# Will this change to a Trainium2 kernel pass its check?

The kernel runs 3 model parts in a row (gpt2xl, stablelm, starcoder3) on the 8 cores of one Trainium2 chip. It is written with Tile and Bass and kept as a source tree under src/, which a build step joins into one file. The check builds it, runs it in the instruction-level simulator with the race detector on, and compares the outputs with a reference. The source before the change passes.

## The change

~~~diff
--- a/src/schedule.py
+++ b/src/schedule.py
@@ -111,13 +111,12 @@
     with section(m, "rows3") as s:
         m.act.tick(m.nc.scalar.activation(m.warm, m.minus_half, mybir.ActivationFunctionType.Exp))
         s.last(m.act, m.warm, m.minus_half)
-        for n in range(2):
+        for n in range(4):
             down2.chunk(m, s, 1, n, m.bank[4 + n])
         mark = enter3.rows(m, s, m.bank[0:4])
         m.sp.wait(mark)
         ready = enter3.centre(m, s, mark)
-        for n in range(2, 4):
-            down2.chunk(m, s, 1, n, m.bank[4 + n])
+        warm.keep(m, s, m.bank[7], 10)
     exchanges.store_y0(m, 1)
     return ready
 def starcoder3(m, x):
@@ -135,17 +134,18 @@
         turned = rotary3.key(m, s)
         views, marks = scores3.past_scores(m, s, rotary3.query(m, s, m.bank[0]), past)
         new_mark = scores3.new_scores(m, s, rotary3.key_columns(m, s, m.bank[4], turned), new)
-        warm.keep(m, s, m.bank[7], 2)
+        down2.finish(m, s, 0, m.bank[5])
+        down2.finish(m, s, 1, m.bank[6])
         mark = scores3.minus_max(m, s, views, marks, new_mark, new, past, m.bank[0])
         warm.keep(m, s, m.bank[7], 2)
         marks = scores3.exponentials(m, s, views, mark, new, past)
-        warm.keep(m, s, m.bank[7], 3)
+        down2.finish(m, s, 2, m.bank[6])
+        down2.finish(m, s, 3, m.bank[7])
         values3.run(m, s, marks, m.bank[4], m.bank[5])
     values3.gather(m, x)
-    with section(m, "finish2") as s:
-        down2.finish(m, s, m.bank[0:4])
-        warm.keep(m, s, m.bank[7], 7)
     down2.send(m, x)
+    with section(m, "wait3") as s:
+        warm.keep(m, s, m.bank[7], 16)
     down2.store(m)
     with section(m, "output3") as s:
         output3.run(m, s, m.bank[6])
--- a/src/stablelm/down.py
+++ b/src/stablelm/down.py
@@ -18,18 +18,18 @@
     for n in range(2) if not j else (2,):
         out = m.recv2[0][:, 1024 * n:1024 * n + 1024] if not j else m.recv2[1]
         x.scatter(out, m.part2[n], "R (S a) n -> S (R a) n")
-def finish(m, s, banks):
-    y = m.y0[OWN, :]
-    for bank, (a, size) in zip(banks, c.CHUNKS):
-        ps = bank.f32[OWN, 0:size]
-        pairs = [(rows_of(m, 16 * j, 32), m.recv2[j][:, a:a + size]) for j in range(2)]
-        m.dve.wait(gemm.chain(m, s, ps, bank, pairs))
-        cut = min(size, c.DIN - a)
-        mark = m.dve.tick(m.nc.vector.tensor_tensor(m.y1[OWN, a:a + cut], ps[:, 0:cut], y[:, a:a + cut], ALU.add))
-        if cut < size:
-            mark = m.dve.tick(m.nc.vector.tensor_tensor(m.y1[OWN, a + cut:a + size], ps[:, cut:size], y[:, 0:size - cut], ALU.add))
-        bank.freed = (mark,)
-        s.last(m.dve, bank.f32, m.y1, m.y0)
+def finish(m, s, n, bank):
+    nc, a, y, one = m.nc, 512 * n, m.y0[OWN, :], m.ident[OWN, OWN]
+    ps, cut = bank.f32[OWN, :], min(512, c.DIN - 512 * n)
+    m.pe.wait(*bank.freed)
+    for j in range(2):
+        nc.tensor.matmul(ps, rows_of(m, 16 * j, 32), m.recv2[j][:, a:a + 512], start=not j, stop=False)
+    if cut < 512:
+        nc.tensor.matmul(ps[:, cut:512], one, y[:, 0:512 - cut], start=False, stop=False)
+    m.act.wait(m.pe.tick(nc.tensor.matmul(ps[:, 0:cut], one, y[:, a:a + cut], start=False, stop=True)))
+    bank.freed = (m.act.tick(nc.scalar.copy(m.y1[OWN, a:a + 512], ps)),)
+    s.last(m.pe, bank.f32, m.pick, m.ident, m.y0, *m.recv2)
+    s.last(m.act, bank.f32, m.y1)
 def send(m, x):
     x.gather(m.y1all, m.y1[OWN, :], "R (j a) n -> S (j R a) n", j=2)
 def store(m):
~~~

## Review

The change moves two chunks of down2 ahead of enter3.rows, and splits down2.finish into four calls in the attention section. What does src/schedule.py do around these lines: which sections, banks and waits stand there before the change?

~~~text
$ cat -n src/schedule.py | sed -n '75,154p'
75	        mark = finish.run(m, s, (0, 1), low, c2.STATS, enter2.statistics(m, s))
76	        centred[0] = enter2.centre(m, s, mark)
77	    block(m, x, 3, low, sums)
78	    with section(m, "turn2") as s:
79	        enter2.turn(m, s, centred[0], m.bank[0])
80	    enter2.gather(m, x)
81	    enter3.gather_residual(m, x)
82	    exchanges.send_y0(m, x, 0)
83	    block(m, x, 4, high)
84	    exchanges.store_y0(m, 0)
85	    block(m, x, 5, low)
86	def stablelm_up(m, x):
87	    with section(m, "hidden_a") as s:
88	        for f in range(3):
89	            hidden2.run(m, s, f, m.bank[4 + 2 * (f % 2):6 + 2 * (f % 2)])
90	    with section(m, "finish_b") as s:
91	        finish.run(m, s, (2, 3, 4, 5), m.bank[0:4], c1.CHUNKS)
92	    exchanges.send_y0(m, x, 1)
93	    with section(m, "hidden_b") as s:
94	        names = ((m.w3[:, :, 0:384], "w_q"), (m.w3[:, :, 384:416], "w_k"), (m.w3[:, :, 416:448], "w_v"))
95	        weights(m, s, [(t, "starcoder3_" + name) for t, name in names])
96	        wide = lambda name: m.ins["starcoder3_" + name][None, :].partition_broadcast(24)
97	        m.stream.load(s, m.b3w, [(m.b3w[:, a:a + n], wide(name)) for a, name, n in ((0, "b_q", 384), (384, "b_k", 32), (416, "b_v", 32))])
98	        m.stream.load(s, m.bo3w, [(m.bo3w, wide("b_o"))])
99	        for f in range(3, c2.FT):
100	            hidden2.run(m, s, f, m.bank[4 + 2 * (f % 2):6 + 2 * (f % 2)])
101	        down2.pad(m, s)
102	def stablelm_down(m, x):
103	    for n in range(4):
104	        with section(m, f"down2_{n}") as s:
105	            if not n:
106	                weights(m, s, [(m.wo3, "starcoder3_w_o")])
107	            down2.chunk(m, s, 0, n, m.bank[n])
108	        if n % 2:
109	            enter3.gather_parts(m, x, n // 2)
110	    down2.scatter(m, x, 0)
111	    with section(m, "rows3") as s:
112	        m.act.tick(m.nc.scalar.activation(m.warm, m.minus_half, mybir.ActivationFunctionType.Exp))
113	        s.last(m.act, m.warm, m.minus_half)
114	        for n in range(2):
115	            down2.chunk(m, s, 1, n, m.bank[4 + n])
116	        mark = enter3.rows(m, s, m.bank[0:4])
117	        m.sp.wait(mark)
118	        ready = enter3.centre(m, s, mark)
119	        for n in range(2, 4):
120	            down2.chunk(m, s, 1, n, m.bank[4 + n])
121	    exchanges.store_y0(m, 1)
122	    return ready
123	def starcoder3(m, x):
124	    ready = stablelm_down(m, x)
125	    with section(m, "project3") as s:
126	        h3 = enter3.turn(m, s, ready, m.bank[0])
127	        warm.keep(m, s, m.bank[7], 6)
128	        project3.run(m, s, h3, m.bank[1])
129	        output3.residual(m, s)
130	        warm.keep(m, s, m.bank[7], 16)
131	    project3.scatter(m, x)
132	    down2.scatter(m, x, 1)
133	    with section(m, "attend3") as s:
134	        past, new = m.bank[1:3], m.bank[3]
135	        turned = rotary3.key(m, s)
136	        views, marks = scores3.past_scores(m, s, rotary3.query(m, s, m.bank[0]), past)
137	        new_mark = scores3.new_scores(m, s, rotary3.key_columns(m, s, m.bank[4], turned), new)
138	        warm.keep(m, s, m.bank[7], 2)
139	        mark = scores3.minus_max(m, s, views, marks, new_mark, new, past, m.bank[0])
140	        warm.keep(m, s, m.bank[7], 2)
141	        marks = scores3.exponentials(m, s, views, mark, new, past)
142	        warm.keep(m, s, m.bank[7], 3)
143	        values3.run(m, s, marks, m.bank[4], m.bank[5])
144	    values3.gather(m, x)
145	    with section(m, "finish2") as s:
146	        down2.finish(m, s, m.bank[0:4])
147	        warm.keep(m, s, m.bank[7], 7)
148	    down2.send(m, x)
149	    down2.store(m)
150	    with section(m, "output3") as s:
151	        output3.run(m, s, m.bank[6])
152	    output3.send(m, x)
153	def phase(m, sems, outs, *stages):
154	    with exchange.opened(m, outs, sems) as cc:
~~~

These lines show that in rows3 the old order put enter3.rows between the two pairs of chunks, and that attend3 uses banks 0 to 5 and 7 and finish2 banks 0 to 3 and 7. In src/stablelm/down.py, which reads and writes do chunk, pad, scatter, finish, send and store make, and on which engines?

~~~text
$ cat -n src/stablelm/down.py | sed -n '1,50p'
1	from concourse import mybir
2	from src.common import flip, gemm
3	from src.common.consts import rows_of
4	from src.stablelm import config as c
5	ALU = mybir.AluOpType
6	OWN = slice(64, 96)
7	def chunk(m, s, j, n, bank):
8	    a, rows = 512 * n, 64 if j else 128
9	    ps = bank.f32[0:rows, :]
10	    pairs = [(m.hid2[0:c.frows(f), f, 128 * j:128 * j + rows], m.wd2[0:c.frows(f), f, a:a + 512]) for f in range(c.FT)]
11	    out = m.part2[2][0:rows, a:a + 512] if j else m.part2[n // 2][:, a % 1024:a % 1024 + 512]
12	    flip.copied(m, s, (m.dve, m.act)[n % 2], out, ps, gemm.chain(m, s, ps, bank, pairs), bank)
13	def pad(m, s):
14	    m.pool.settle()
15	    m.pool.tick(m.nc.gpsimd.memset(m.part2[2][64:128, :], 0.0))
16	    s.last(m.pool, m.part2[2])
17	def scatter(m, x, j):
18	    for n in range(2) if not j else (2,):
19	        out = m.recv2[0][:, 1024 * n:1024 * n + 1024] if not j else m.recv2[1]
20	        x.scatter(out, m.part2[n], "R (S a) n -> S (R a) n")
21	def finish(m, s, banks):
22	    y = m.y0[OWN, :]
23	    for bank, (a, size) in zip(banks, c.CHUNKS):
24	        ps = bank.f32[OWN, 0:size]
25	        pairs = [(rows_of(m, 16 * j, 32), m.recv2[j][:, a:a + size]) for j in range(2)]
26	        m.dve.wait(gemm.chain(m, s, ps, bank, pairs))
27	        cut = min(size, c.DIN - a)
28	        mark = m.dve.tick(m.nc.vector.tensor_tensor(m.y1[OWN, a:a + cut], ps[:, 0:cut], y[:, a:a + cut], ALU.add))
29	        if cut < size:
30	            mark = m.dve.tick(m.nc.vector.tensor_tensor(m.y1[OWN, a + cut:a + size], ps[:, cut:size], y[:, 0:size - cut], ALU.add))
31	        bank.freed = (mark,)
32	        s.last(m.dve, bank.f32, m.y1, m.y0)
33	def send(m, x):
34	    x.gather(m.y1all, m.y1[OWN, :], "R (j a) n -> S (j R a) n", j=2)
35	def store(m):
36	    m.nc.sync.dma_start(m.outs[1], m.y1all[0:192, :], cond=m.pid == 0, max_dma_last_dim=2048)
~~~

These lines show that the old finish let DVE add y0 while PE multiplied rows_of and recv2 through gemm.chain, and that chunk alternates DVE and ACT copies into part2. They leave open how a section and an engine clock order a tile. In which files are section, last, settle, wait, tick, chain, copied, keep and rows_of defined?

~~~text
$ grep -rnE 'def |^class ' src/common
src/common/flip.py:4:def transposes(m, s, src, tiles, banks, split, *ready):
src/common/flip.py:21:def scaled(m, s, flipped, dst, gains, biases, *free, first=None):
src/common/flip.py:37:def copied(m, s, line, dst, ps, mark, bank, *free):
src/common/norm.py:4:def stats(m, s, src, chunks, st, mv, ready, again=0):
src/common/norm.py:10:def aggregate(m, s, st, mv, n, mark, again=0):
src/common/norm.py:18:def scales(m, s, mv, eps, mark, bias=True):
src/common/norm.py:29:def centred(m, s, line, out, src, mv, *ready):
src/common/warm.py:1:def keep(m, s, bank, n, *ready):
src/common/arena.py:16:class Bank:
src/common/arena.py:17:    def __init__(self, nc, n):
src/common/arena.py:21:class Arena:
src/common/arena.py:22:    def __init__(self, nc):
src/common/arena.py:28:    def place(self, name, zone, at, shape, dtype=BF16):
src/common/gemm.py:1:def chain(m, s, out, bank, pairs, *ready):
src/common/gemm.py:13:def twins(m, s, rows, cols, bank, pairs, *ready):
src/common/lines.py:2:class Line:
src/common/lines.py:3:    def __init__(self, m, name, engine, step=1):
src/common/lines.py:6:    def tick(self, inst):
src/common/lines.py:10:    def wait(self, *marks):
src/common/lines.py:16:    def mark(self):
src/common/lines.py:18:    def settle(self):
src/common/lines.py:20:class Section:
src/common/lines.py:21:    def __init__(self, m, serial):
src/common/lines.py:23:    def last(self, line, *tensors):
src/common/lines.py:27:    def fill(self, done):
src/common/lines.py:35:def section(m, name):
src/common/lines.py:43:def make(m):
src/common/stream.py:3:class Stream:
src/common/stream.py:4:    def __init__(self, m):
src/common/stream.py:8:    def load(self, s, dst, parts, *after, reads=(), by=None):
src/common/stream.py:18:def tiled(dst, src):
src/common/tables.py:2:def place(m):
src/common/consts.py:5:def make(m):
src/common/consts.py:17:def rows(queue, stage, vector, at, n):
src/common/consts.py:22:def columns(m, stage, cols, n, bank):
src/common/consts.py:26:def turned(m, s, stage, cols, at, n, bank, *ready):
src/common/consts.py:35:def pick(m, stage):
src/common/consts.py:41:def rows_of(m, first, n):
src/common/exchange.py:4:class Phase:
src/common/exchange.py:5:    def __init__(self, m, cc):
(45 lines in all)
~~~

The grep places Line and Section in src/common/lines.py. Hazards so far: recv2[1] read before its collective, and bank reuse. How do section, last, wait and tick order accesses?

~~~text
$ cat -n src/common/lines.py | sed -n '1,60p'
1	from contextlib import contextmanager
2	class Line:
3	    def __init__(self, m, name, engine, step=1):
4	        self.name, self.e, self.sem, self.step = name, engine, m.tc.alloc_semaphore("line_" + name), step
5	        self.n, self.seen, self.part = 0, {}, None
6	    def tick(self, inst):
7	        inst.then_inc(self.sem, self.step)
8	        self.n += self.step
9	        return self, self.n, self.part
10	    def wait(self, *marks):
11	        for mark in marks:
12	            if mark is None or mark[2] != self.part or self.seen.get(mark[0].name, 0) >= mark[1]:
13	                continue
14	            self.seen[mark[0].name] = mark[1]
15	            self.e.wait_ge(mark[0].sem, mark[1])
16	    def mark(self):
17	        return self, self.n, self.part
18	    def settle(self):
19	        self.wait(self.mark())
20	class Section:
21	    def __init__(self, m, serial):
22	        self.m, self.ends, self.serial = m, {}, serial
23	    def last(self, line, *tensors):
24	        for t in tensors:
25	            name = t.tensor.name
26	            self.ends.setdefault(name, [self.m.arena.whole[name], {}])[1][line.name] = (line, line.n)
27	    def fill(self, done):
28	        for t, by in self.ends.values():
29	            for line, n in by.values():
30	                done.setdefault((line.sem, n), []).append(t)
31	        for line in self.m.lines:
32	            if line.n:
33	                done.setdefault((line.sem, line.n), [])
34	@contextmanager
35	def section(m, name):
36	    done, s = {}, Section(m, m.sections)
37	    m.sections += 1
38	    for line in m.lines:
39	        line.n, line.seen, line.part = 0, {}, s.serial
40	    with m.tc.tile_critical(name=name, done=done):
41	        yield s
42	        s.fill(done)
43	def make(m):
44	    nc = m.nc
45	    m.sections = 0
46	    m.pe, m.act, m.dve, m.pool, m.sp = (
47	        Line(m, n, e) for n, e in (("pe", nc.tensor), ("act", nc.scalar), ("dve", nc.vector), ("pool", nc.gpsimd), ("sp", nc.sync)))
48	    m.lines = [m.pe, m.act, m.dve, m.pool, m.sp]
~~~

The lines show that a section resets each Line count, that marks of another section are skipped in wait, and that s.last names, per tensor and line, the count at which the tensor is released through done. Bank 7 now holds chunk 3 and then warm.keep. Does keep wait for the bank's freed marks?

~~~text
$ cat -n src/common/warm.py | sed -n '1,20p'
1	def keep(m, s, bank, n, *ready):
2	    m.pe.wait(*ready, *bank.freed)
3	    rhs = m.zeros.unsqueeze(1).to_broadcast([128, 8, 64])
4	    for _ in range(n):
5	        inst = m.nc.tensor.matmul(bank.f32, m.ident, rhs, start=True, stop=True)
6	    m.pe.tick(inst)
7	    s.last(m.pe, m.ident, m.zeros, bank.f32)
~~~

keep waits for bank.freed. The open hazard is the wait in values3 on bank 5. In src/starcoder3/values.py, which waits precede the matmuls into banks 4 and 5, and on which engine are they read?

~~~text
$ cat -n src/starcoder3/values.py | sed -n '1,50p'
1	from concourse import mybir
2	from src.common import gemm
3	from src.starcoder3 import config as c
4	ALU = mybir.AluOpType
5	def run(m, s, marks, total, mix):
6	    nc = m.nc
7	    out = mix.f32
8	    m.pe.wait(*marks, *mix.freed)
9	    pairs = [(m.ones, m.P3[:, j, :]) for j in range(c.NJ)] + [(m.ones[0:3, :], m.pnew)]
10	    m.dve.wait(gemm.chain(m, s, total.f32[:, 0:72], total, pairs))
11	    rs = m.dve.tick(nc.vector.reciprocal(m.rs, total.f32[:, 0:72]))
12	    total.freed = (rs,)
13	    s.last(m.dve, total.f32)
14	    for a in range(c.PAIRS):
15	        cols = slice(12 * a, 12 * a + 12)
16	        for j in range(c.NJ):
17	            nc.tensor.matmul(out[:, cols], m.V3[:, a, j, :], m.P3[:, j, cols], start=j == 0, stop=False)
18	        g = 128 * (a // 3)
19	        inst = nc.tensor.matmul(out[:, cols], m.vnb[:, g:g + 128], m.pnew[:, cols], start=False, stop=True)
20	    m.dve.wait(m.pe.tick(inst), rs)
21	    mark = m.dve.tick(nc.vector.tensor_tensor(m.mixT3, out[:, 0:72], m.rs, ALU.mult))
22	    mix.freed = (mark,)
23	    s.last(m.pe, m.V3, m.vnb, mix.f32)
24	    s.last(m.dve, m.mixT3, m.rs, mix.f32)
25	def gather(m, x):
26	    x.gather(m.mixall, m.mixT3, "R p n -> S p R n")
~~~

values3.run waits for mix.freed, so bank 5 cannot be restarted before the ACT copy of the first finish; banks 1 to 3 and 0 are not taken by finish. Open: the arrival of recv2[1]. In src/common/exchange.py, how are scatter and gather issued and how is an arrival awaited?

~~~text
$ cat -n src/common/exchange.py | sed -n '1,70p'
1	from concourse import mybir
2	from concourse.replica_groups import get_cc_xor_peer_info
3	CHIP = [list(range(8))]
4	class Phase:
5	    def __init__(self, m, cc):
6	        self.m, self.cc, self.used = m, cc, 0
7	    def slot(self):
8	        self.used += 1
9	        return self.cc.sems[self.used - 1]
10	    def gather(self, out, src, pattern, **sizes):
11	        sem = self.slot()
12	        inc = self.cc.remote_dma_broadcast_einops(out, src, remote_sem=sem, repeat=pattern, sizes=sizes)
13	        self.cc.wait_inc(sem, inc, acquire=[out])
14	    def scatter(self, out, src, pattern, **sizes):
15	        sem = self.slot()
16	        inc = self.cc.remote_dma_broadcast_einops(out, src, remote_sem=sem, rearrange=pattern, sizes=sizes)
17	        self.cc.wait_inc(sem, inc, acquire=[out])
18	    def to_rank0(self, out, src):
19	        cc, sem, m = self.cc, self.slot(), self.m
20	        peers = [get_cc_xor_peer_info(rank, rank) for rank in range(1, 8)]
21	        for arm in m.tc.SwitchCoreId([mybir.EngineType.Pool]):
22	            rank = arm.logical % 8
23	            if rank:
24	                peer = get_cc_xor_peer_info(arm.logical, rank, node_id_4=arm.node_id_4)
25	                cc.remote_dma(out[rank], src, remote_sem=sem, pid=peer.peer_pid, routing_id=peer.peer_routing_id,
26	                              dma_engine_mask=peer.peer_dma_mask)
27	            else:
28	                cc.wait_entry_barrier(synchronizes=[out])
29	                cc.wait_inc(sem, sum(p.peer_dma_mask.bit_count() for p in peers), acquire=[out])
30	        m.nc.sync.dma_start(out[0], src)
31	def opened(m, outs, sems):
32	    return m.tc.collective(replica_groups=CHIP, sems=sems, shared_outs=outs)
~~~

src/common/exchange.py shows one send and one wait_inc with acquire per gather or scatter, so no count changes. Open: the fourth finish sends stop=True for the first cut columns of bank 7 alone, and keep then restarts that bank. The ordering of PE matmuls at partition 64 with 32 rows of contraction is a further open point of the new finish. What is written in docs/ on accumulation groups, start and stop flags, and PE tile positions?

~~~text
$ grep -rnE '[Gg]roup check|group_check|accumulation group|tile_position|pending|stop=|zero region|row group|quadrant' docs
(library or docs, not printed)
~~~

Which docs pages describe tile_critical, how a section's start waits for a tile, and the done dictionary?

~~~text
$ grep -rnE 'tile_critical|done=|shared_outs|wait_inc' docs
(library or docs, not printed)
~~~

The greps in docs/ pointed to docs/trainium-docs/programming-models/02-tile.md lines 118 to 165 on sections and done; the start flag clears bits only in the quadrants written. What does each engine wait for at the entry of a section with done?

~~~text
$ cat -n docs/trainium-docs/programming-models/02-tile.md | sed -n '116,172p'
(library or docs, not printed)
~~~

The Tile page says that with done a body instruction waits for earlier work on its tensors, while the order inside the body is left to the kernel. The earlier grep pointed to docs/trainium-docs/memories/02-psum.md lines 166 to 206 for the group check and the bank rule. Do they cover a partial stop, and two row tiles of PE in one bank?

~~~text
$ cat -n docs/trainium-docs/memories/02-psum.md | sed -n '164,210p'
(library or docs, not printed)
~~~

On the simulator's group check, the PSUM page has a stop flag close the one group open in a bank and quadrant, for matmuls that do not skip the check; whether writes of matmuls on different tiles land in order it leaves open. Does flip.copied in src/common/flip.py list each copy's destination and bank and set freed?

~~~text
$ cat -n src/common/flip.py | sed -n '30,48p'
30	        else:
31	            inst = m.nc.scalar.activation(out, ps, ACT.Identity, bias=biases(k, r), scale=gains(k, r))
32	        if k + 1 == len(flipped) or flipped[k + 1][2] is not bank:
33	            marks[line.name] = line.tick(inst)
34	            bank.freed = (marks[line.name],)
35	            s.last(line, bank.f32, out, gains(k, r), biases(k, r))
36	    return tuple(marks.values())
37	def copied(m, s, line, dst, ps, mark, bank, *free):
38	    line.wait(mark, *free)
39	    mark = line.tick(m.nc.vector.tensor_copy(dst, ps) if line is m.dve else m.nc.scalar.copy(dst, ps))
40	    bank.freed = (mark,)
41	    s.last(line, dst, bank.f32)
42	    return mark
~~~

The last lines show that flip.copied lists destination and bank and sets freed. The remaining open point is matmuls of 128 and 32 rows in one bank. Does the changed kernel run through the check with matching outputs?

## Verdict

1. The change moves two down2 chunks ahead of enter3.rows, makes finish add y0 on PE and copy on ACT, and puts its four calls into attend3. PE reads y0, listed by s.last.
2. Banks: rows uses 0 to 3, the chunks 4 to 7. flip.copied sets freed and keep waits for it, so bank 7 is not restarted early. In attend3, values.py line 8 waits for mix.freed, now the ACT copy of bank 5; the third finish waits for the ACT copy of the second before reusing bank 6; the freed mark of bank 7 is from rows3 and is skipped, so the fourth finish follows keep's matmuls on PE. wait3 restarts bank 7 after the copy that s.last lists for ACT.
3. recv2[1]: before the change it was read in finish2. wait_inc acquires recv2 before attend3 is traced, and the Tile page says a body instruction waits for earlier work on its tensors, with done given. The sends precede attend3, so no cycle appears.
4. Groups: the stop of the fourth finish covers its first cut columns alone; in the simulator's group check, as the PSUM page has it, a stop closes the group per bank and quadrant, so keep may start.
5. Open, and weighing most: PE matmuls with 128 and then 32 rows at partition 64 in one bank. They overlap in rows and PE likely keeps their order. The identity product is exact, so values likely match.

Forecast: passes.

## The check

~~~text
tile_stack_gpt2xl_stablelm_starcoder3.py: 43 modules, 1492 lines
Relative error of output 0 in the simulator: 3.959e-03
Relative error of output 1 in the simulator: 5.572e-03
Relative error of output 2 in the simulator: 6.179e-03
1 passed
~~~

## What the pass rests on

The check passed, with relative errors of 3.959e-03, 5.572e-03 and 6.179e-03, so the mixed row heights in one bank did no harm there. The pass does not show which wait carries finish. This patch is to find out: does the check fail when ACT no longer waits for the PE group that it copies?

The new finish orders the ACT copy into y1own after the PE group with one wait, m.act.wait on the tick of the last identity matmul. The patch keeps that tick and all counts but drops the wait. In attend3 the ACT copy of bank 5 then follows an earlier copy on ACT, and nothing read orders it after that call's three matmuls, which start later on PE. The kernel should fail with a data race on bank 5, likely a RaceCondition or PSUM bank conflict between PE and ACT, and otherwise with stale sums in y1own.

~~~diff
--- a/src/stablelm/down.py
+++ b/src/stablelm/down.py
@@ -26,7 +26,7 @@
         nc.tensor.matmul(ps, rows_of(m, 16 * j, 32), m.recv2[j][:, a:a + 512], start=not j, stop=False)
     if cut < 512:
         nc.tensor.matmul(ps[:, cut:512], one, y[:, 0:512 - cut], start=False, stop=False)
-    m.act.wait(m.pe.tick(nc.tensor.matmul(ps[:, 0:cut], one, y[:, a:a + cut], start=False, stop=True)))
+    m.pe.tick(nc.tensor.matmul(ps[:, 0:cut], one, y[:, a:a + cut], start=False, stop=True))
     bank.freed = (m.act.tick(nc.scalar.copy(m.y1[OWN, a:a + 512], ps)),)
     s.last(m.pe, bank.f32, m.pick, m.ident, m.y0, *m.recv2)
     s.last(m.act, bank.f32, m.y1)
~~~

The build should pass and the simulator should stop with a data race between the PE matmuls and the ACT copy on a PSUM bank used by finish, most likely bank 5.

~~~text
tile_stack_gpt2xl_stablelm_starcoder3.py: 43 modules, 1492 lines
E   concourse.bass_interp.WorkerRaceCondition: Worker process crashed during simulation: 1 (exit code 1), 2 (exit code 1), 3 (exit code 1), 4 (exit code 1), 5 (exit code 1), 6 (exit code 1), 7 (exit code 1), 8 (exit code 1)
E   Worker 1 raised bass_rust.PsumBankConflict: PSUM bank conflict (core 0): Activation READ(bank5) and the earlier PE WRITE(bank5) both use PSUM bank 5, partitions 64-95, and nothing orders them: the earlier instruction is PE instruction #1414 and engine Activation is only synchronized with PE instructions through #1409. Two engines may not access one 2048-byte PSUM bank within the same 32-partition quadrant at the same time, reads included and whether or not their bytes overlap (here partitions 64-95 on PE and 64-95 on Activation): the bank is one single-ported RAM per partition and the hardware does not arbitrate. On trn2 the NEFF runs to completion and NRT reports TRAINIUM_NC_ERROR_TYPE_PSUM_COLLISION (NRT_EXEC_COMPLETED_WITH_ERR, code 1004), a colliding read can return corrupted data and a colliding Activation or DVE write is mostly dropped; measured for every pairing of a PE write, an Activation read or write and a DVE read or write in one block, clean across quadrants and across banks. Order the two with a semaphore wait, or put them on different banks. (neuron-cc's scheduler 
E   Prior Instruction I-4233 :  PE Matmult wait:S[DMAHOSTGEN3_88]>=128 out=[dt.float32@bank5_set+32768:[[512, 32], [1, 512]]] in=[dt.bfloat16@timed_kernel/recv21_188_set:[[2048, 128], [1, 512]], dt.bfloat16@timed_kernel/pick_100_set+32:[[112, 128], [1, 32]]] start_tensor_calc=False stop_tensor_calc=False tile_size=(128, 32) tile_position=(0, 64)  layer=timed_kernel
E   Current Instruction I-4235 : ACT TensorCopy wait:S[line_pe]>=201 out=[dt.bfloat16@timed_kernel/y1own_189_set+131072:[[2048, 32], [1, 512]]] in=[dt.float32@bank5_set+32768:[[512, 32], [1, 512]]]  update:S[line_act]++1 layer=timed_kernel
E   Prior WRITE AP: PhysicalAccessPattern(ap=[[512, 32], [1, 512]], offset=32768, dtype=dt.float32, dynamic_ap_info=None, memref='bank5', memsetref='bank5_set', shape_register=None, bass_ap=None)
E   Current READ AP: PhysicalAccessPattern(ap=[[512, 32], [1, 512]], offset=32768, dtype=dt.float32, dynamic_ap_info=None, memref='bank5', memsetref='bank5_set', shape_register=None, bass_ap=None)
E   Prior Instruction Traceback:
E     File "test_sim_stack_gpt2xl_stablelm_starcoder3.py", line 1161, in test_tile_stack_gpt2xl_stablelm_starcoder3
E       _rtest()
E     File "test_sim_stack_gpt2xl_stablelm_starcoder3.py", line 867, in test_tile_stack_gpt2xl_stablelm_starcoder3
E       _ret = tile_stack_gpt2xl_stablelm_starcoder3_kernel(tc, ins, outs)
E     File "src/main.py:30, in tile_stack_gpt2xl_stablelm_starcoder3_kernel
E       schedule__run(m)
E     File "src/schedule.py:164, in schedule__run
E       schedule__phase(m, 13, [*m.p16, *m.p8, *m.recv2, m.q72, m.kn, m.vn, m.mixall, m.y1all, m.y2], schedule__starcoder3)
E     File "src/schedule.py:157, in schedule__phase
E       stage(m, x)
E     File "src/schedule.py:137, in schedule__starcoder3
E       stablelm_down__finish(m, s, 0, m.bank[5])
E     File "src/stablelm/down.py:26, in stablelm_down__finish
E       nc.tensor.matmul(ps, common_consts__rows_of(m, 16 * j, 32), m.recv2[j][:, a:a + 512], start=not j, stop=False)
E   Current Instruction Traceback:
E     File "test_sim_stack_gpt2xl_stablelm_starcoder3.py", line 1161, in test_tile_stack_gpt2xl_stablelm_starcoder3
E       _rtest()
E     File "test_sim_stack_gpt2xl_stablelm_starcoder3.py", line 867, in test_tile_stack_gpt2xl_stablelm_starcoder3
E       _ret = tile_stack_gpt2xl_stablelm_starcoder3_kernel(tc, ins, outs)
E     File "src/main.py:30, in tile_stack_gpt2xl_stablelm_starcoder3_kernel
E       schedule__run(m)
E     File "src/schedule.py:164, in schedule__run
E       schedule__phase(m, 13, [*m.p16, *m.p8, *m.recv2, m.q72, m.kn, m.vn, m.mixall, m.y1all, m.y2], schedule__starcoder3)
E     File "src/schedule.py:157, in schedule__phase
E       stage(m, x)
E     File "src/schedule.py:137, in schedule__starcoder3
E       stablelm_down__finish(m, s, 0, m.bank[5])
E     File "src/stablelm/down.py:30, in stablelm_down__finish
E       bank.freed = (m.act.tick(nc.scalar.copy(m.y1[stablelm_down__OWN, a:a + 512], ps)),)
E   (The other workers' errors are in this exception's `raised`, and on stderr.)
1 failed
~~~

## Why

In `src/stablelm/down.py`, each call of the changed `finish` has ACT wait for the tick of its last identity matmul on `line_pe` before it copies the PSUM bank into `y1own`. The change passed with that wait. With the wait removed and the tick kept, worker 1 raised `PsumBankConflict` on bank 5, partitions 64-95: ACT was synchronized with PE only through #1409, while the earlier PE write, a `recv2` matmul of the first call, was #1414. The patch removed the wait from all four calls, so the runs do not isolate the other three, nor the arrival of `recv2`, the bank reuse or the mixed row heights.

In the versions that passed, the engine reading `finish`'s bank first waited for PE's matmuls into it; with this wait removed from the changed `finish`, the check failed.

Read before the verdict: src/schedule.py:75-154, src/stablelm/down.py:1-50, src/common/lines.py:1-60, src/common/warm.py:1-20, src/starcoder3/values.py:1-50, src/common/exchange.py:1-70, docs/trainium-docs/programming-models/02-tile.md:116-172, docs/trainium-docs/memories/02-psum.md:164-210, src/common/flip.py:30-48.
